# Will this change to a Trainium2 kernel pass its check?

The kernel runs 3 model parts in a row (gpt2xl, stablelm, starcoder3) on the 8 cores of one Trainium2 chip. It is written with Tile and Bass and kept as a source tree under src/, which a build step joins into one file. The check builds it, runs it in the instruction-level simulator with the race detector on, and compares the outputs with a reference. The source before the change passes.

## The change

~~~diff
--- a/src/chain.py
+++ b/src/chain.py
@@ -33,7 +33,8 @@
     yield Urgent(2)
     yield from s("proj0", projection.add(p.wo, p.own[0]))
     p.small.groups.flip()
-    yield from s("ln2_0", p.norm2[0].run(p.own[0].x1, small.groups, p.head, 3))
+    p.small.tails.flip()
+    yield from s("ln2_0", p.norm2[0].run(p.own[0].x1, small, p.head, 3))
     p.head.close()
     p.mlp = [mlp.Mlp(k, c, p.w, n, p.small.later) for c, n in zip(CHUNKS, p.norm2)]
     middle = p.middle = Middle(p)
@@ -45,14 +46,13 @@
     yield from pause(0.9 * EXCHANGE)
     p.small.later.flip()
     yield from s("up0", p.mlp[0].up())
+    yield Mark("up0")
     yield from s("down0", p.mlp[0].down(middle.finish.sum.turn_done))
     yield Mark("down0")
     yield from pause(0.7 * SUM)
     yield Urgent(2)
     yield from s("norm2", middle.finish.add())
-    k.stream.issue(*p.w2.rest_loads(), after=middle.finish.sum.wait)
     yield from s("norm2", p.stable.run(middle.finish.y, small, middle.exchange, middle.norm))
-    middle.exchange.send(middle.rows)
     yield Mark("norm2")
     yield Urgent(False)
     p.w3, p.cache = load3.Weights(k), Cache(k)
@@ -77,5 +77,5 @@
         finish.sum.join(add, 0)
         projection = p.projection[1]
         projection.sum.join(add, add.add(projection.sum.moves(projection.part)))
-        self.rows1, self.norm, self.rows = (add.add(m) for m in (p.norm2[1].moves(), p.stable.moves(), finish.store()))
+        self.norm = add.add(p.stable.moves())
 
--- a/src/common/groups.py
+++ b/src/common/groups.py
@@ -1,5 +1,5 @@
 from src.common.norms import rsqrt
-from src.common.types import ALU, F32, PARTS
+from src.common.types import ALU, BF16, F32, PARTS
 def averager(k, name, n, weight, double=None):
     tile = k.arena.tile(name, [PARTS, PARTS], F32)
     k.nc.gpsimd.tensor_scalar_mul(tile[:], k.consts.same_token(n)[:], weight)
@@ -23,6 +23,24 @@
     nc.vector.scalar_tensor_tensor(out[:, 1:2], out[:, 0:1], out[:, 0:1], ps[:, 1:2], op0=ALU.mult, op1=ALU.subtract, reverse1=True)
     rsqrt(k, out[:, 2:3], out[:, 1:2], eps, name)
     return out
+class Tails:
+    def __init__(self, k, name, n):
+        self.k, self.n = k, n
+        self.tile = k.arena.tile(name, [PARTS, PARTS], BF16)
+        self.pick = k.arena.tile("pick_" + name, [PARTS, n], BF16)
+    def prepare(self):
+        self.k.nc.gpsimd.memset(self.tile[:], 0.0)
+        self.k.nc.gpsimd.tensor_copy(self.pick[:], self.k.consts.same_token(self.n)[:, 0 : self.n])
+    def place(self, pieces):
+        for rows, at, source in pieces:
+            count, width = source.shape[1:]
+            out = self.tile[rows, at : at + count * width].rearrange("p (a i) -> p a i", a=count)
+            self.k.nc.vector.tensor_copy(out, source)
+    def turn(self, out, gain, bias):
+        k, width = self.k, out.shape[-1]
+        ps = k.arena.flip(F32)
+        k.nc.tensor.matmul(ps[:, 0:width], self.tile[:], self.pick[:, 0:width], start=True, stop=True)
+        k.nc.vector.tensor_scalar(out, ps[:, 0:width], gain, bias, op0=ALU.mult, op1=ALU.add)
 def scale_shift(k, out, x, gain, bias, temp):
     shape = list(x.shape)
     k.nc.vector.tensor_tensor(temp, x, gain.unsqueeze(2).to_broadcast(shape), ALU.mult)
--- a/src/common/vectors.py
+++ b/src/common/vectors.py
@@ -6,7 +6,7 @@
     def add(self, key, *sources):
         self.index[key], at = self.count, 0
         for src in sources:
-            width = src.shape[0]
+            width = src.shape[0] * (src.shape[1] if len(src.shape) > 1 else 1)
             self.loads.append((self.count, 1, at, width, src.unsqueeze(0)))
             at += width
         self.count += 1
@@ -19,7 +19,11 @@
             self.loads.append((self.count + full, 1, 0, rest, vector[full * PARTS : length].unsqueeze(0)))
         self.count += full + (rest > 0)
     def load(self):
-        return Load([self.raw], [(self.raw[row : row + rows, at : at + width], src) for row, rows, at, width, src in self.loads])
+        pairs = []
+        for row, rows, at, width, src in self.loads:
+            out = self.raw[row : row + rows, at : at + width]
+            pairs.append((out.rearrange("r (a i) -> r a i", i=src.shape[-1]) if len(src.shape) > 2 else out, src))
+        return Load([self.raw], pairs)
     def clear(self):
         assert self.count <= PARTS
         self.raw = self.k.arena.tile(self.name + "_rows", [self.count, PARTS], BF16)
@@ -39,27 +43,20 @@
 class GroupVectors:
     def __init__(self, k, name, width):
         self.k, self.name, self.width, self.sources = k, name, width, {}
-        self.blocks, self.rest = divmod(width, PARTS)
+        self.blocks = width // PARTS
     def add(self, key, vector):
         self.sources[key] = vector.rearrange("(g c) -> g c", g=4)
     def load(self):
         self.raw = self.k.arena.tile(self.name + "_rows", [4 * len(self.sources), self.width], BF16)
         return Load([self.raw], [(self.raw[4 * i : 4 * i + 4, :], src) for i, src in enumerate(self.sources.values())])
     def flip(self):
-        k, nc, n = self.k, self.k.nc, len(self.sources)
-        count = self.blocks + (self.rest > 0)
+        k, nc, n, count = self.k, self.k.nc, len(self.sources), self.blocks
         self.tile = k.arena.tile(self.name, [PARTS, n, count, 4], F32)
         ps = k.arena.flip()
-        view = ps[:, 0 : count * 4 * n].rearrange("p (b i g) -> p i b g", b=count, i=n)
         for b in range(count):
-            size = PARTS if b < self.blocks else self.rest
             at = b * 4 * n
-            nc.tensor.transpose(ps[:size, at : at + 4 * n], self.raw[:, b * PARTS : b * PARTS + size], k.consts.ident[: 4 * n, : 4 * n])
-        nc.vector.tensor_copy(self.tile[:, :, 0 : self.blocks, :], view[:, :, 0 : self.blocks, :])
-        if self.rest:
-            nc.vector.tensor_copy(self.tile[: self.rest, :, self.blocks, :], view[: self.rest, :, self.blocks, :])
+            nc.tensor.transpose(ps[:, at : at + 4 * n], self.raw[:, b * PARTS : (b + 1) * PARTS], k.consts.ident[: 4 * n, : 4 * n])
+        nc.vector.tensor_copy(self.tile[:], ps[:, 0 : count * 4 * n].rearrange("p (b i g) -> p i b g", b=count, i=n))
     def main(self, key):
-        return self.tile[:, list(self.sources).index(key), 0 : self.blocks, :].rearrange("p b g -> p (b g)")
-    def tail(self, key):
-        return self.tile[: self.rest, list(self.sources).index(key), self.blocks, :]
+        return self.tile[:, list(self.sources).index(key)].rearrange("p b g -> p (b g)")
 
--- a/src/filler.py
+++ b/src/filler.py
@@ -21,7 +21,7 @@
         yield from s("qkv1", qkv.project_qk(k, SECOND, att.qk, h, heads, (part,)))
     yield from order
     yield Mark("queries")
-    k.stream.issue(p.small.later.load(), *p.w.up_loads(), after=p.projection[0].sum.wait)
+    k.stream.issue(*p.w.up_loads(), p.small.later.load(), after=p.projection[0].sum.wait)
     yield Urgent(True)
     yield from s("max1", maxima.scores(SECOND.tiles, range(OWN_HEADS)))
     yield 0, 1200
@@ -31,7 +31,9 @@
     p.w2 = load2.Weights(k)
     k.stream.issue(*p.w.down_loads(), *p.w2.main_loads(), *p.small.last_loads(), after=p.norm2[0].wait)
     projection = p.projection[1]
+    yield Until("up0")
     yield from s("mix1", attend.Mix(k, SECOND, heads, projection.place).run(lead=3))
+    k.stream.issue(*p.w2.rest_loads())
     yield Urgent(False)
     yield Until("down0")
     yield from s("proj1", projection.project(p.wo))
@@ -41,11 +43,12 @@
     yield Until("own1")
     yield from s("proj1", projection.add(p.wo, p.own[1]))
     k.stream.issue(*p.w2.down_loads(), after=projection.sum.wait)
-    yield from s("ln2_1", p.norm2[1].run(p.own[1].x1, small.groups, p.middle.exchange, p.middle.rows1))
     yield Until("norm2")
     p.middle.exchange.close()
-    p.tail = tail.Tail(p)
-    p.tail.exchange.open()
+    end = p.tail = tail.Tail(p)
+    end.exchange.open()
+    yield from s("ln2_1", p.norm2[1].run(p.own[1].x1, small, end.exchange, end.rows1))
+    end.exchange.send(end.rows0)
     yield Mark("tail")
     yield Urgent(False)
     yield from pause(1.1 * EXCHANGE)
@@ -53,7 +56,7 @@
     p.mlp[1].prepare()
     yield from s("up1", p.mlp[1].up())
     yield Mark("up1")
-    finish, end = p.last_finish, p.tail
+    finish = p.last_finish
     yield from s("down1", p.mlp[1].down(finish.sum.turn_done, scalar_only=True))
     yield from pause(0.6 * SUM)
     yield Until("scores3")
--- a/src/gpt2xl/norm2.py
+++ b/src/gpt2xl/norm2.py
@@ -1,58 +1,49 @@
 from src.common.exchange import gather
-from src.common.groups import averager, combine, moments, scale_shift
+from src.common.groups import Tails, averager, combine, moments, scale_shift
 from src.common.norms import normalize, split
-from src.common.types import ALU, BF16, CORES, F32, PARTS
+from src.common.types import BF16, CORES, F32, PARTS
 from src.common.weave import pe
 from src.gpt2xl.config import BLOCKS, COL, EPS, MAIN_KT, TAIL
 class Norm2:
     def __init__(self, k, chunk):
         self.k, self.chunk, tile = k, chunk, k.arena.tile
-        n = chunk.n
-        self.own = tile(chunk.name("h2_own"), [PARTS, MAIN_KT, n], BF16)
-        self.own_tail = tile(chunk.name("h2_own_tail"), [TAIL, 4, n], BF16)
-        self.h = tile(chunk.name("h2"), [PARTS, CORES, MAIN_KT, n], BF16)
-        self.tail = tile(chunk.name("h2_tail"), [PARTS, CORES, n], BF16)
+        self.own = tile(chunk.name("h2_own"), [PARTS, MAIN_KT + 1, chunk.n], BF16)
+        self.h = tile(chunk.name("h2"), [PARTS, CORES, MAIN_KT + 1, chunk.n], BF16)
+        self.tails = Tails(k, chunk.name("tails"), chunk.n)
     def prepare(self):
         chunk = self.chunk
         self.avg = averager(self.k, chunk.name("avg"), chunk.n, 1.0 / chunk.groups)
-        self.k.nc.gpsimd.memset(self.tail[4 * TAIL : PARTS], 0.0)
-    def run(self, x1, vec, exchange, group):
+        self.tails.prepare()
+    def run(self, x1, small, exchange, group):
         k, chunk = self.k, self.chunk
         m = k.arena.tile("ln2_m", [PARTS, 2], F32)
         moments(k, m, split(x1, chunk.width, COL), "ln2_bn")
         yield 0, 500 + 500 * chunk.pieces
         stats = combine(k, [(self.avg, m)], EPS, "ln2")
-        rows = k.arena.tile("ln2_rows", [PARTS, 2 * COL], BF16)
-        normalize(k, rows[:, 0 : chunk.width], x1[:], stats[:, 0:1], stats[:, 2:3])
+        rows = k.arena.tile("ln2_rows", [PARTS, 2 * COL], BF16)[:, 0 : chunk.width]
+        normalize(k, rows, x1[:], stats[:, 0:1], stats[:, 2:3])
         yield 100, 1800 + 300 * chunk.pieces
-        self.flip(rows, vec)
+        self.flip(rows, small)
         yield pe(PARTS, 4 * chunk.pieces), 0
         self.wait = exchange.send(group)
-    def flip(self, rows, vec):
-        k, nc, n, pieces, groups = self.k, self.k.nc, self.chunk.n, self.chunk.pieces, self.chunk.groups
+    def flip(self, rows, small):
+        k, nc, n, pieces = self.k, self.k.nc, self.chunk.n, self.chunk.pieces
         kts = lambda ap: ap.rearrange("p (b a) n -> p b a n", a=pieces) if len(ap.shape) == 3 else ap.rearrange("p (b a) -> p b a", a=pieces)
-        gains = [(vec.main("gpt2xl_" + key), vec.tail("gpt2xl_" + key)) for key in ("g_m", "b_m")]
+        gain, bias = (small.groups.main("gpt2xl_" + key) for key in ("g_m", "b_m"))
+        ends = rows.rearrange("p (a c) -> p a c", c=COL)[:, :, COL - TAIL : COL]
+        group = lambda g: slice(g * n, (g + 1) * n)
+        self.tails.place([(group(g), g * pieces * TAIL, ends[group(g)]) for g in range(self.chunk.groups)])
         for a in range(pieces):
             ps = k.arena.flip()
-            for b in range(BLOCKS + 1):
-                width = PARTS if b < BLOCKS else TAIL
-                nc.tensor.transpose(ps[:width, b * PARTS : (b + 1) * PARTS], rows[:, a * COL + b * PARTS : a * COL + b * PARTS + width], k.consts.ident[:])
+            for b in range(BLOCKS):
+                nc.tensor.transpose(ps[:, b * PARTS : (b + 1) * PARTS], rows[:, a * COL + b * PARTS : a * COL + (b + 1) * PARTS], k.consts.ident[:])
             temp = k.arena.tile("ln2_temp", [PARTS, MAIN_KT, 32], F32)
             flat = temp[:].rearrange("p k n -> p (k n)")[:, 0 : BLOCKS * PARTS].rearrange("p (k n) -> p k n", n=n)
             main = ps[:, 0 : BLOCKS * PARTS].rearrange("p (k n) -> p k n", n=n)
-            out, gain, bias = (kts(x)[:, :, a] for x in (self.own[:], gains[0][0], gains[1][0]))
-            scale_shift(k, out, main, gain, bias, flat)
-            small = slice(0, TAIL)
-            tail = ps[small, BLOCKS * PARTS : 4 * PARTS].rearrange("p (g n) -> p g n", n=n)
-            temp = k.arena.tile("ln2_tail_temp", [TAIL, PARTS], F32)
-            out, gain, bias = (kts(x)[:, :, a] for x in (self.own_tail[:], gains[0][1], gains[1][1]))
-            scale_shift(k, out, tail, gain, bias, temp[:].rearrange("p (g n) -> p g n", n=n))
+            scale_shift(k, kts(self.own[:, 0:MAIN_KT])[:, :, a], main, kts(gain)[:, :, a], kts(bias)[:, :, a], flat)
+        self.tails.turn(self.own[:, MAIN_KT, :], small.tails.col("g_m"), small.tails.col("b_m"))
     def moves(self):
-        flat = lambda ap: ap.rearrange("p k n -> p (k n)")
-        return [
-            gather(self.h[:].rearrange("p r k n -> p r (k n)"), flat(self.own[:]), "R p f -> S p R f"),
-            gather(self.tail[0 : 4 * TAIL], self.own_tail[:], "R i G n -> S (G i) R n"),
-        ]
+        return [gather(self.h[:].rearrange("p r k n -> p r (k n)"), self.own[:].rearrange("p k n -> p (k n)"), "R p f -> S p R f")]
     def moving(self, kt):
-        return self.h[:, :, kt, :] if kt < MAIN_KT else self.tail[:]
+        return self.h[:, :, kt, :]
 
--- a/src/gpt2xl/plan.py
+++ b/src/gpt2xl/plan.py
@@ -20,12 +20,12 @@
         Item("ln1_sums", 2, F32, "ln1", "ln1"),
         Item("hT0", KT * 256, BF16, "ln1", "qkv0"),
         Item("h1_every", KT * 512, BF16, "ln1", "qkv1"),
-        Item("hT1", KT * 512, BF16, "qkv1", "max1"),
+        Item("hT1", KT * 512, BF16, "qkv1", "up0"),
         Item("h1_own", KT * 64, BF16, "ln1", "qkv1"),
         Item("w_qk", KT * 2 * OWN_COLS, BF16, "ln1", "qkv1"),
         Item("w_shared", KT * PARTS, BF16, "ln1", "qkv1"),
         Item("w_shared_q", KT * HD, BF16, "ln1", "qkv1"),
-        Item("w_v", KT * OWN_COLS, BF16, "ln1", "max1"),
+        Item("w_v", KT * OWN_COLS, BF16, "ln1", "up0"),
         *[Item("own_" + n, w, F32, "ln1", "qkv1") for n, w in (("ranks", 8), ("rank", 1), ("row", 1), ("step", 2))],
         Item("shared_v", 6 * HD, BF16, "qkv0", "proj1"),
         Item("own_stats", 8, F32, "qkv1", "proj1"),
@@ -33,7 +33,7 @@
         Item("own_pt", 6 * HD, BF16, "qkv1", "proj1"),
         Item("own_kv1", CHUNKS[1].n, BF16, "qkv0", "qkv1"),
         Item("wo_own", 2 * D, BF16, "ln1", "proj1"),
-        Item("wo_shared", D, BF16, "ln1", "ln2_1"),
+        Item("wo_shared", D, BF16, "ln1", "proj1"),
         Item("w_up_tail", UP, BF16, "qkv0", "up1"),
         Item("w_down_last", D, BF16, "qkv0", "att3"),
         Item("b_down", D, BF16, "qkv0", "out3"),
@@ -50,14 +50,13 @@
         Item("ln2_power", 1, F32, "qkv1", "ln2_1", bufs=2),
         Item("ln2_rows", 2 * COL, BF16, "qkv1", "ln2_1"),
         Item("ln2_temp", MAIN_KT * 32, F32, "qkv1", "ln2_1"),
-        Item("ln2_tail_temp", PARTS, F32, "qkv1", "ln2_1"),
     ]
     out += [Item(f"w_up{b}", 4 * UP, BF16, "qkv0", "up1") for b in range(3)]
     out += [Item(f"w_down{i}", 2 * D, BF16, "qkv0", "att3") for i in range(3)]
     return out + [Item("q_all", OWN_HEADS * T, BF16, "ln1", "att1"), *[Item(f"k{h}", T, BF16, "ln1", "att1") for h in range(OWN_HEADS)]]
 LIVES = (
-    (("qkv0", "qkv1"), "qkv1", ("qkv1", "proj1"), ("qkv1", "max1"), ("ln1", "att1"), ("max1", "down0"), ("att1", "proj1"), ("proj1", "down2"), "ln1", ("max1", "proj1")),
-    (("att1", "proj1"), "ln2_1", ("proj1", "out3"), ("proj1", "down2"), ("max1", "up1"), ("up1", "att3"), ("up1", "out3"), ("att3", "out3"), "max1", ("gate2", "out3")),
+    (("qkv0", "qkv1"), "qkv1", ("qkv1", "proj1"), ("qkv1", "max1"), ("ln1", "up0"), ("up0", "att1"), ("att1", "proj1"), ("proj1", "down2"), "ln1", ("max1", "proj1")),
+    (("att1", "proj1"), "proj1", ("proj1", "out3"), ("proj1", "down2"), ("max1", "up1"), ("up1", "att3"), ("up1", "out3"), ("att3", "out3"), "max1", ("ln2_1", "out3")),
 )
 def of_chunk(c, proj, summed, x1, own, every, hidden, part, y0, oparts, parts):
     n = c.n
@@ -65,9 +64,8 @@
         ("avg", PARTS, F32, "ln1", own[1]), ("xg_own", c.width, BF16, "ln1", summed), ("x1", c.width, F32, *x1),
         ("mix_shared", n, BF16, "ln1", summed), ("mask_own", c.tokens, BF16, "ln1", "proj1"), ("own_keys", c.tokens, F32, "ln1", "qkv0"),
         ("own_query", 1, F32, "ln1", "qkv0"), ("own_q", n, BF16, "qkv0", "proj1"),
-        ("all_kv", CORES * n, BF16, "ln1", "proj1"), ("own_h", KT * n, BF16, "ln1", "qkv1"), ("h2_own", MAIN_KT * n, BF16, *own),
-        ("h2_own_tail", 4 * n, BF16, *own), ("h2", CORES * MAIN_KT * n, BF16, *every),
-        ("h2_tail", CORES * n, BF16, "ln1", every[1]), ("hidden", len(UP_TILES) * c.tokens, BF16, *hidden),
+        ("all_kv", CORES * n, BF16, "ln1", "proj1"), ("own_h", KT * n, BF16, "ln1", "qkv1"), ("h2_own", KT * n, BF16, *own),
+        ("h2", CORES * KT * n, BF16, *every), ("tails", PARTS, BF16, "ln1", own[1]), ("pick_tails", n, BF16, "ln1", own[1]), ("hidden", len(UP_TILES) * c.tokens, BF16, *hidden),
         ("part", c.turns * D, BF16, *part), ("y0", c.width, BF16, *y0), ("parts", CORES * c.width, BF16, *parts),
     ]
     rows += [(name, c.turns * PARTS, BF16, "ln1", proj[1]) for name in ("mix_pair", "mix_third")]
--- a/src/phases.py
+++ b/src/phases.py
@@ -1,5 +1,5 @@
 ORDER = (
-    "ln1", "qkv0", "qkv1", "max1", "att1", "down0", "proj1", "ln2_1", "gate2", "down2", "up1", "norm3", "down1b",
+    "ln1", "qkv0", "qkv1", "max1", "up0", "att1", "proj1", "ln2_1", "gate2", "down2", "up1", "norm3", "down1b",
     "qkv3", "att3", "out3", "end",
 )
 INDEX = {name: i for i, name in enumerate(ORDER)}
--- a/src/program.py
+++ b/src/program.py
@@ -33,7 +33,7 @@
         self.wo = load.Out(k)
         self.own = [load.OwnRows(k, c) for c in CHUNKS]
         qk, value, shared, query = self.att.loads()
-        k.stream.issue(qk, shared, value, self.wo.load(), query, small.groups.load(), *(o.load() for o in self.own))
+        k.stream.issue(qk, shared, value, self.wo.load(), query, small.groups.load(), small.tails.load(), *(o.load() for o in self.own))
         norm.prepare()
         heads = self.heads = qkv.Heads(k)
         self.shared = SharedHead(k)
--- a/src/small.py
+++ b/src/small.py
@@ -7,7 +7,8 @@
 from src.starcoder3.load import Small
 def items():
     return [
-        Item("vec_groups_rows", g.COL, BF16, "ln1", "att1"), Item("vec_groups", 64, F32, "ln1", "up1"),
+        Item("vec_groups_rows", g.COL, BF16, "ln1", "att1"), Item("vec_groups", 48, F32, "ln1", "up1"),
+        Item("vec_tails_rows", PARTS, BF16, "ln1", "att1"), Item("vec_tails", 2, F32, "ln1", "gate2"),
         Item("vec_later_rows", PARTS, BF16, "ln1", "att1"), Item("vec_later", 34, F32, "ln1", "down1b"),
         Item("vec_groups3_rows", c.COL, BF16, "ln1", "down2"), Item("vec_groups3", 32, F32, "ln1", "down1b"),
     ]
@@ -21,20 +22,22 @@
         later = self.later = Vectors(k, "vec_later")
         later.add_all("b_up", ins["gpt2xl_b_up"], g.UP)
         later.add("b_up_last", *[ins["gpt2xl_b_up"][g.UP - g.UP_TILES[-1] : g.UP]] * (PARTS // g.UP_TILES[-1]))
+        tails = self.tails = Vectors(k, "vec_tails")
+        ends = lambda vector: vector.rearrange("(g c) -> g c", g=4)[:, g.COL - g.TAIL : g.COL]
         for key in ("g_m", "b_m"):
             groups.add("gpt2xl_" + key, ins["gpt2xl_" + key][:])
+            tails.add(key, ends(ins["gpt2xl_" + key][:]))
             vector = ins["stablelm_" + key]
             groups.add("stablelm_" + key, vector[0 : s.PREV])
             at = s.PREV + 3 * PARTS
             later.add_all(key + "_dup", vector[s.PREV : at], 3 * PARTS)
-            later.add(key + "_dup16", vector[at : at + s.TAIL])
-            later.add(key + "_dup48", vector[at + s.TAIL : s.D])
+            later.add(key + "_tails", ends(vector[0 : s.PREV]), vector[at : s.D])
         groups3 = self.groups3 = GroupVectors(k, "vec_groups3", c.COL)
         for key in ("g_a", "b_a"):
             vector = ins["starcoder3_" + key]
             groups3.add(key, vector[0 : c.PREV])
             later.add_all(key + "_dup", vector[c.PREV : c.D], c.D - c.PREV)
-        for part in (first, later):
+        for part in (first, later, tails):
             part.clear()
         self.rows3 = Small(k)
     def last_loads(self):
--- a/src/stablelm/norm.py
+++ b/src/stablelm/norm.py
@@ -1,21 +1,19 @@
 from src.common.exchange import gather
-from src.common.groups import averager, combine, moments, scale_shift
+from src.common.groups import Tails, averager, combine, moments, scale_shift
 from src.common.norms import normalize
-from src.common.types import ALU, BF16, CORES, F32, PARTS
+from src.common.types import BF16, CORES, F32, PARTS
 from src.common.weave import pe
 from src.stablelm.config import BLOCKS, D, EPS, MAIN_KT, OWN, PREV_COL, SLOT, SPLIT, TAIL
 class Norm:
     def __init__(self, k):
         self.k, tile = k, k.arena.tile
-        self.own = tile("h2s_own", [PARTS, MAIN_KT, OWN], BF16)
-        self.tail = tile("h2s_tail", [TAIL, 4, OWN], BF16)
-        self.dup16 = tile("h2s_dup16", [TAIL, OWN], BF16)
-        self.dup48 = tile("h2s_dup48", [SPLIT, OWN], BF16)
-        self.h = tile("h2s", [PARTS, CORES, MAIN_KT, OWN], BF16)
-        self.mixed = tile("h2s_mixed", [PARTS, CORES, OWN], BF16)
+        self.own = tile("h2s_own", [PARTS, MAIN_KT + 1, OWN], BF16)
+        self.h = tile("h2s", [PARTS, CORES, MAIN_KT + 1, OWN], BF16)
+        self.tails = Tails(k, "n2_tails", SLOT)
     def prepare(self):
         self.avg_a = averager(self.k, "avg2_a", SLOT, SPLIT / D, double=slice(0, 2 * SLOT))
         self.avg_b = averager(self.k, "avg2_b", SLOT, (PREV_COL - SPLIT) / D, double=slice(0, SLOT))
+        self.tails.prepare()
     def run(self, y0, small, exchange, group):
         k, tile = self.k, self.k.arena.tile
         a, b = tile("n2_a", [PARTS, 2], F32), tile("n2_b", [PARTS, 2], F32)
@@ -31,27 +29,21 @@
         self.wait = exchange.send(group)
     def flip(self, rows, small):
         k, nc, vec, groups = self.k, self.k.nc, small.later, small.groups
+        group = lambda g: slice(g * SLOT, (g + 1) * SLOT)
+        end = rows[:, PREV_COL - TAIL : PREV_COL].unsqueeze(1)
+        pieces = [(group(g), g * TAIL, end[group(g)]) for g in range(4)]
+        pieces += [(group(0), 4 * TAIL, end[group(0)]), (group(1), 5 * TAIL, rows[group(1), 0:SPLIT].unsqueeze(1))]
+        self.tails.place(pieces)
         ps = k.arena.flip()
-        for b in range(BLOCKS + 1):
-            width = PARTS if b < BLOCKS else TAIL
-            nc.tensor.transpose(ps[:width, b * PARTS : (b + 1) * PARTS], rows[:, b * PARTS : b * PARTS + width], k.consts.ident[:])
+        for b in range(BLOCKS):
+            nc.tensor.transpose(ps[:, b * PARTS : (b + 1) * PARTS], rows[:, b * PARTS : (b + 1) * PARTS], k.consts.ident[:])
         main = ps[:, 0 : BLOCKS * PARTS].rearrange("p (k j) -> p k j", j=SLOT)[:, :, 0:OWN]
-        low = slice(0, TAIL)
-        tail = ps[low, BLOCKS * PARTS : 4 * PARTS].rearrange("p (g j) -> p g j", j=SLOT)[:, :, 0:OWN]
-        temp = lambda rows, n: k.arena.tile("n2_temp", [rows, 12, OWN], F32)[:, 0:n, :]
-        scale_shift(k, self.own[:, 0:12, :], main, groups.main("stablelm_g_m"), groups.main("stablelm_b_m"), temp(PARTS, 12))
-        scale_shift(k, self.own[:, 12:MAIN_KT, :], main[:, 0:12:4, :], vec.cols("g_m_dup", 3), vec.cols("b_m_dup", 3), temp(PARTS, 3))
-        scale_shift(k, self.tail[:], tail, groups.tail("stablelm_g_m"), groups.tail("stablelm_b_m"), temp(TAIL, 4))
-        for out, x, key, part in ((self.dup16, tail[:, 0, :], "dup16", low), (self.dup48, main[0:SPLIT, 1, :], "dup48", slice(0, SPLIT))):
-            nc.vector.tensor_scalar(out[:], x, vec.col("g_m_" + key, 0, part), vec.col("b_m_" + key, 0, part), op0=ALU.mult, op1=ALU.add)
+        temp = lambda n: k.arena.tile("n2_temp", [PARTS, 12, OWN], F32)[:, 0:n, :]
+        scale_shift(k, self.own[:, 0:12, :], main, groups.main("stablelm_g_m"), groups.main("stablelm_b_m"), temp(12))
+        scale_shift(k, self.own[:, 12:MAIN_KT, :], main[:, 0:12:4, :], vec.cols("g_m_dup", 3), vec.cols("b_m_dup", 3), temp(3))
+        self.tails.turn(self.own[:, MAIN_KT, :], vec.col("g_m_tails"), vec.col("b_m_tails"))
     def moves(self):
-        at = 4 * TAIL
-        return [
-            gather(self.h[:].rearrange("p r k n -> p r (k n)"), self.own[:].rearrange("p k n -> p (k n)"), "R p f -> S p R f"),
-            gather(self.mixed[0:at], self.tail[:], "R i G n -> S (G i) R n"),
-            gather(self.mixed[at : at + TAIL], self.dup16[:], "R p n -> S p R n"),
-            gather(self.mixed[at + TAIL : PARTS], self.dup48[:], "R p n -> S p R n"),
-        ]
+        return [gather(self.h[:].rearrange("p r k n -> p r (k n)"), self.own[:].rearrange("p k n -> p (k n)"), "R p f -> S p R f")]
     def moving(self, kt):
-        return self.h[:, :, kt, :] if kt < MAIN_KT else self.mixed[:]
+        return self.h[:, :, kt, :]
 
--- a/src/stablelm/plan.py
+++ b/src/stablelm/plan.py
@@ -1,29 +1,27 @@
 from src.common.arena import Item
 from src.common.types import BF16, CORES, F32, PARTS
-from src.stablelm.config import BLOCKS_OUT, COL, D, HID, MAIN_KT, OWN, PREV_COL, T, TILES
+from src.stablelm.config import BLOCKS_OUT, COL, D, HID, MAIN_KT, OWN, PREV_COL, SLOT, T, TILES
 def items():
     out = [
         Item("avg2_a", PARTS, F32, "ln1", "ln2_1"),
         Item("avg2_b", PARTS, F32, "ln1", "ln2_1"),
         Item("x2", COL, BF16, "ln1", "down1b"),
-        Item("n2_rows", PREV_COL, BF16, "down0", "ln2_1"),
-        Item("n2_temp", 12 * OWN, F32, "down0", "ln2_1"),
-        Item("h2s_own", MAIN_KT * OWN, BF16, "down0", "gate2"),
-        Item("h2s_tail", 4 * OWN, BF16, "down0", "gate2"),
-        Item("h2s_dup16", OWN, BF16, "down0", "gate2"),
-        Item("h2s_dup48", OWN, BF16, "down0", "gate2"),
-        Item("h2s", CORES * MAIN_KT * OWN, BF16, "max1", "gate2"),
-        Item("h2s_mixed", CORES * OWN, BF16, "max1", "gate2"),
+        Item("n2_rows", PREV_COL, BF16, "att1", "ln2_1"),
+        Item("n2_temp", 12 * OWN, F32, "att1", "ln2_1"),
+        Item("h2s_own", (MAIN_KT + 1) * OWN, BF16, "att1", "gate2"),
+        Item("h2s", CORES * (MAIN_KT + 1) * OWN, BF16, "max1", "gate2"),
+        Item("n2_tails", PARTS, BF16, "ln1", "ln2_1"),
+        Item("pick_n2_tails", SLOT, BF16, "ln1", "ln2_1"),
         Item("w_in2_dup", 3 * 2 * HID, BF16, "proj1", "gate2"),
         Item("w_in2_mixed", 2 * HID, BF16, "proj1", "gate2"),
         Item("tanh2", T, F32, "ln2_1", "gate2", bufs=2),
         Item("silu2", T, F32, "ln2_1", "gate2", bufs=2),
         Item("hidden2", (TILES + 1) * T, BF16, "proj1", "down2"),
         Item("part2", CORES * BLOCKS_OUT * OWN, BF16, "gate2", "norm3"),
-        Item("parts2", CORES * BLOCKS_OUT * OWN + 8, BF16, "gate2", "norm3"),
+        Item("parts2", CORES * BLOCKS_OUT * OWN + 8, BF16, "ln2_1", "norm3"),
         Item("y1", COL, BF16, "down2", "qkv3"),
     ]
-    out += [Item(f"w_in2_{b}", 4 * 2 * HID, BF16, ("att1", "att1", "down0")[b], "gate2") for b in range(3)]
+    out += [Item(f"w_in2_{b}", 4 * 2 * HID, BF16, ("up0", "up0", "att1")[b], "gate2") for b in range(3)]
     out += [Item(f"w_down2_{i}", 3 * D, BF16, "ln2_1", "down2") for i in range(2)]
-    return out + [Item("n2_" + n, s, F32, "down0", "ln2_1") for n, s in (("bn", 12), ("a", 2), ("b", 2), ("stats", 4), ("stats_power", 1))]
+    return out + [Item("n2_" + n, s, F32, "att1", "ln2_1") for n, s in (("bn", 12), ("a", 2), ("b", 2), ("stats", 4), ("stats_power", 1))]
 
--- a/src/starcoder3/plan.py
+++ b/src/starcoder3/plan.py
@@ -17,12 +17,12 @@
         Item("n3_rows", PREV // 4, BF16, "down2", "down1b"),
         Item("n3_temp", 16 * ODD, F32, "down2", "down1b"),
         Item("h3_own", KT * ODD, BF16, "down2", "qkv3"),
-        Item("h3_every", CORES * KT * ODD, BF16, "gate2", "qkv3"),
+        Item("h3_every", CORES * KT * ODD, BF16, "ln2_1", "qkv3"),
         Item("h3", KT * SLOT, BF16, "down2", "qkv3"),
         Item("qkv_own", IN_COL, BF16, "down2", "att3"),
-        Item("q_rows", CORES * QC, BF16, "gate2", "att3"),
-        Item("k_rows", CORES * KC, BF16, "gate2", "att3"),
-        Item("v_new", 4 * CORES * KC, BF16, "gate2", "att3"),
+        Item("q_rows", CORES * QC, BF16, "ln2_1", "att3"),
+        Item("k_rows", CORES * KC, BF16, "ln2_1", "att3"),
+        Item("v_new", 4 * CORES * KC, BF16, "ln2_1", "att3"),
         Item("q_t", (HEADS + KV) * 4, BF16, "down1b", "att3"),
         Item("q_pad", PAIRS * SLOT, BF16, "ln1", "att3"),
         Item("p3", TILES * PARTS + 4, BF16, "down1b", "att3", bufs=2),
@@ -32,7 +32,7 @@
         Item("sums3", 8, F32, "down1b", "att3", bufs=2),
         Item("mix3", PARTS, BF16, "down1b", "att3", bufs=2),
         Item("mix3_own", HEADS * SEQS, BF16, "down2", "out3"),
-        Item("mix3_every", CORES * HEADS * SEQS, BF16, "gate2", "out3"),
+        Item("mix3_every", CORES * HEADS * SEQS, BF16, "ln2_1", "out3"),
         Item("mix3_t", HEADS * SLOT, BF16, "out3", "out3"),
         Item("x3", OUT_COL, BF16, "ln1", "out3"),
         Item("y2_own", OUT_COL, BF16, "down2", "end"),
--- a/src/tail.py
+++ b/src/tail.py
@@ -13,7 +13,8 @@
         self.attend = Attend(k, p.pad, p.cache, self.new)
         self.share, self.store = out3.Share(k, self.attend.own), out3.Store(k)
         finish = p.last_finish = Finish(k, CHUNKS[1], p.own[1], p.w, p.small.rows3.ones)
-        self.exchange = add = Exchange(k, p.finish2.sum.moves(p.mlp2.part), p.norm3.moves(), p.finish2.store())
+        self.exchange = add = Exchange(k, p.finish2.sum.moves(p.mlp2.part), p.norm3.moves(), p.finish2.store(), stream="tail")
+        self.rows1, self.rows0 = add.add(p.norm2[1].moves()), add.add(p.middle.finish.store())
         self.queries, self.mix, self.out = (add.add(m) for m in (self.new.moves, self.share.moves, self.store.moves))
         p.finish2.sum.join(add, 0)
         p.finish2.sum.prepare()
~~~

## Review

The change moves two groups, rows1 and rows0, from the middle exchange to the tail exchange, and filler.py opens the tail exchange after mark norm2. How does src/common/exchange.py number groups, semaphores, triggers and the stream argument?

~~~text
$ cat -n src/common/exchange.py | sed -n '1,46p'
1	from src.common.types import CORES
2	GROUPS = [list(range(CORES))]
3	EXCHANGE = 10000
4	SUM = 9000
5	class Move:
6	    def __init__(self, form, out, src, pattern, **sizes):
7	        self.form, self.out, self.src, self.pattern = form, out, src, pattern
8	        self.sizes = dict(sizes)
9	        if form != "repeat":
10	            self.sizes["S"] = CORES
11	    def issue(self, cc, sem):
12	        return cc.remote_dma_broadcast_einops(self.out, self.src, remote_sem=sem, sizes=self.sizes or None, **{self.form: self.pattern})
13	def gather(out, src, pattern, **sizes):
14	    return Move("repeat", out, src, pattern, **sizes)
15	def scatter(out, src, pattern, **sizes):
16	    return Move("rearrange", out, src, pattern, **sizes)
17	class Exchange:
18	    def __init__(self, k, *groups, stream=None):
19	        self.k, self.stream, self.groups = k, stream, [list(g) for g in groups]
20	    def add(self, moves):
21	        self.groups.append(list(moves))
22	        return len(self.groups) - 1
23	    def open(self):
24	        outs = [m.out for g in self.groups for m in g]
25	        self.block = self.k.tc.collective(replica_groups=GROUPS, shared_outs=outs, sems=len(self.groups), stream=self.stream)
26	        self.cc = self.block.__enter__()
27	        self.totals, self.left = [0] * len(self.groups), [list(g) for g in self.groups]
28	        self.triggers = [[] for _ in self.groups]
29	        return self
30	    def push(self, group, count):
31	        for move in self.left[group][:count]:
32	            traced = self.k.nc.cur_bb.bb.instructions
33	            before = len(traced)
34	            self.totals[group] += move.issue(self.cc, self.cc.sems[group])
35	            self.triggers[group] += [one.name for one in traced[before:] if "RemoteDMABroadcast" in type(one).__name__]
36	        self.left[group] = self.left[group][count:]
37	    def read_on_arrival(self, group, reader):
38	        assert self.triggers[group]
39	        for name in self.triggers[group]:
40	            self.k.tc.declare_no_dep(reader.ins, name, reason="the arrivals cover this core's part")
41	    def send(self, group=0):
42	        self.push(group, len(self.left[group]))
43	        return self.cc.wait_inc(self.cc.sems[group], self.totals[group], acquire=[m.out for m in self.groups[group]])
44	    def close(self):
45	        assert not any(self.left)
46	        self.block.__exit__(None, None, None)
~~~

exchange.py line 25 hands the stream name to the library. Where does lib/concourse define collective, its streams, its semaphores and its shared outputs?

~~~text
$ grep -rnE 'def collective|stream.*(sem|queue)|class .*[Cc]ollective|shared_outs' lib/concourse
(library or docs, not printed)
~~~

The grep pointed to TileCollectiveContext at lib/concourse/tile.py line 603. What does the class say of barriers, streams and reuse of semaphores when a block is entered and left?

~~~text
$ cat -n lib/concourse/tile.py | sed -n '603,682p'
(library or docs, not printed)
~~~

The plan items that the change edits take their first and last phase from src/phases.py. How does src/common/arena.py place items by those lives?

~~~text
$ cat -n src/common/arena.py | sed -n '1,53p'
1	from random import Random
2	from src.common.types import BANK, BF16, F32, PARTS, size_of
3	from src.phases import INDEX
4	LIMIT = 207 * 1024
5	class Item:
6	    def __init__(self, name, elements, dtype, first, last, bufs=1):
7	        self.name, self.bufs = name, bufs
8	        self.each = (elements * size_of(dtype) + 31) // 32 * 32
9	        self.nbytes = self.each * bufs
10	        self.first, self.last = INDEX[first], INDEX[last]
11	def meet(a, b):
12	    return a.first <= b.last and b.first <= a.last
13	def first_fit(items):
14	    offsets, done, height = {}, [], 0
15	    for it in items:
16	        at = 0
17	        for other in sorted((o for o in done if meet(o, it)), key=lambda o: offsets[o.name]):
18	            if at + it.nbytes <= offsets[other.name]:
19	                break
20	            at = max(at, offsets[other.name] + other.nbytes)
21	        offsets[it.name] = at
22	        height = max(height, at + it.nbytes)
23	        done.append(it)
24	    return height, offsets
25	def place(items):
26	    items, noise, lowest = sorted(items, key=lambda i: i.name), Random(1), None
27	    for attempt in range(400):
28	        weight = (1, 2, 4, 8, 16, 64)[attempt % 6]
29	        spread = 0.0 if attempt < 6 else 0.4
30	        keys = {i.name: -(i.last - i.first + weight) * i.nbytes * (1 + spread * noise.random()) for i in items}
31	        height, offsets = first_fit(sorted(items, key=lambda i: (keys[i.name], i.name)))
32	        if height <= LIMIT:
33	            return offsets
34	        lowest = min(lowest or height, height)
35	    raise AssertionError(f"the plan needs {lowest} bytes a partition")
36	class Arena:
37	    def __init__(self, tc, stack, items):
38	        self.items = {i.name: i for i in items}
39	        assert len(self.items) == len(items)
40	        self.offsets = place(items)
41	        self.pool = stack.enter_context(tc.sbuf_pool(name="arena", bufs=1))
42	        self.psum = stack.enter_context(tc.psum_pool(name="psum", bufs=2))
43	    def tile(self, name, shape, dtype):
44	        item, elements = self.items[name], 1
45	        for d in shape[1:]:
46	            elements *= d
47	        used = (elements * size_of(dtype) + 31) // 32 * 32
48	        assert used == item.each or (used < item.each and item.bufs == 1), (name, shape)
49	        return self.pool.tile(list(shape), dtype, name=name, tag=name, bufs=item.bufs, offset=self.offsets[name])
50	    def acc(self, dtype=F32):
51	        return self.psum.tile([PARTS, BANK // size_of(dtype)], dtype, name="acc", tag="acc", bufs=6)
52	    def flip(self, dtype=BF16):
53	        return self.psum.tile([PARTS, BANK // size_of(dtype)], dtype, name="flip" + str(size_of(dtype)), tag="flip", bufs=2)
~~~

The marks are part of what decides which process traces next. How does src/common/weave.py pick the next process, and what do Urgent, Until and pause do to the trace order?

~~~text
$ cat -n src/common/weave.py | sed -n '1,52p'
1	CLOCK = 1.95
2	def pe(columns, count=1):
3	    return count * max(columns / CLOCK, 30)
4	class Mark:
5	    def __init__(self, name):
6	        self.name = name
7	class Until(Mark):
8	    pass
9	class Urgent:
10	    def __init__(self, level):
11	        self.level = int(level)
12	def run(*stages):
13	    for stage in stages:
14	        for _ in stage:
15	            pass
16	def pause(wait):
17	    yield 0, wait
18	def turn(thread, marks):
19	    while True:
20	        step = next(thread["stage"], None)
21	        if step is None:
22	            thread["done"] = True
23	            return None
24	        if isinstance(step, Until):
25	            if step.name not in marks:
26	                thread["until"] = step.name
27	                return None
28	        elif isinstance(step, Mark):
29	            marks.add(step.name)
30	        elif isinstance(step, Urgent):
31	            thread["level"] = step.level
32	        else:
33	            return step
34	def interleave(*threads):
35	    now, marks = 0, set()
36	    state = [dict(stage=t, ready=0, until=None, level=0, done=False) for t in threads]
37	    while state:
38	        free = [s for s in state if s["until"] is None or s["until"] in marks]
39	        assert free, [s["until"] for s in state]
40	        ready = [s for s in free if s["ready"] <= now]
41	        if not ready:
42	            now = min(s["ready"] for s in free)
43	            continue
44	        pick = max(ready, key=lambda s: s["level"])
45	        pick["until"] = None
46	        step = turn(pick, marks)
47	        if pick["done"]:
48	            state.remove(pick)
49	        elif step:
50	            now += step[0]
51	            pick["ready"] = now + step[1]
52	    return now
~~~

filler.py now issues rest_loads before it waits for mark down0, while hidden0 ends in att1. Which tiles do main_loads, rest_loads and down_loads fill?

~~~text
$ cat -n src/stablelm/load.py | sed -n '1,43p'
1	from src.common.stream import Load
2	from src.common.types import BF16, PARTS
3	from src.stablelm.config import BLOCKS, D, HALF, HID, PREV, PREV_COL, TAIL, TILES
4	class Weights:
5	    def __init__(self, k):
6	        self.k = k
7	    def rows(self, kt, i, cols):
8	        if kt < 4 * BLOCKS:
9	            return self.main[kt // 4][:, kt % 4, i, cols]
10	        return self.dup[:, kt - 4 * BLOCKS, i, cols] if kt < 4 * BLOCKS + 3 else self.mixed[:, i, cols]
11	    def _inputs(self):
12	        return [self.k.ins["stablelm_" + n] for n in ("w_gate", "w_up")]
13	    def main_loads(self):
14	        out = []
15	        self.main = [self.k.arena.tile(f"w_in2_{b}", [PARTS, 4, 2, HID], BF16) for b in range(BLOCKS)]
16	        for b in range(BLOCKS):
17	            src = [w[0:PREV, :].rearrange("(g c) n -> c g n", g=4)[b * PARTS : (b + 1) * PARTS] for w in self._inputs()]
18	            out.append(Load([self.main[b]], [(self.main[b][:, :, i, :], src[i]) for i in range(2)]))
19	        return out
20	    def rest_loads(self):
21	        tile, ws, pairs = self.k.arena.tile, self._inputs(), []
22	        self.dup = tile("w_in2_dup", [PARTS, 3, 2, HID], BF16)
23	        self.mixed = tile("w_in2_mixed", [PARTS, 2, HID], BF16)
24	        dup = [w[PREV : PREV + 3 * PARTS, :].rearrange("(b p) n -> p b n", p=PARTS) for w in ws]
25	        out = [Load([self.dup], [(self.dup[:, :, i, :], dup[i]) for i in range(2)])]
26	        for i, w in enumerate(ws):
27	            for g in range(4):
28	                end = (g + 1) * PREV_COL
29	                pairs.append((self.mixed[g * TAIL : (g + 1) * TAIL, i, :], w[end - TAIL : end, :]))
30	            pairs.append((self.mixed[4 * TAIL : PARTS, i, :], w[PREV + 3 * PARTS : D, :]))
31	        return out + [Load([self.mixed], pairs)]
32	    def down_loads(self):
33	        w, out = self.k.ins["stablelm_w_down"], []
34	        self.down = [self.k.arena.tile(f"w_down2_{i}", [PARTS, 3, D], BF16) for i in range(2)]
35	        self.k.nc.gpsimd.memset(self.down[1][HALF:PARTS, 2, :], 0.0)
36	        for i in range(2):
37	            full = 3 if i == 0 else TILES - 3
38	            a = 3 * i * PARTS
39	            pairs = [(self.down[i][:, 0:full, :], w[a : a + full * PARTS, :].rearrange("(m p) c -> p m c", p=PARTS))]
40	            if i == 1:
41	                pairs.append((self.down[1][0:HALF, 2, :], w[TILES * PARTS : HID, :]))
42	            out.append(Load([self.down[i]], pairs))
43	        return out
~~~

The item hidden0 gets the life up0 to att1. When does src/gpt2xl/mlp.py allocate, write and read hidden and part?

~~~text
$ cat -n src/gpt2xl/mlp.py | sed -n '1,49p'
1	from src.common.matmul import product
2	from src.common.weave import pe
3	from src.common.types import ACT, BF16, CORES, PARTS
4	from src.gpt2xl.config import COL, D, MAIN_KT, UP_TILES
5	class Mlp:
6	    def __init__(self, k, chunk, w, norm, vec):
7	        self.k, self.chunk, self.w, self.norm, self.vec = k, chunk, w, norm, vec
8	        self.hidden = k.arena.tile(chunk.name("hidden"), [PARTS, len(UP_TILES), chunk.tokens], BF16)
9	        self.part = k.arena.tile(chunk.name("part"), [PARTS, chunk.turns, D], BF16)
10	    def prepare(self):
11	        self.k.nc.vector.memset(self.hidden[:, 6, :], 0.0)
12	    def up(self):
13	        k, nc, n = self.k, self.k.nc, self.chunk.tokens
14	        order = dict(r=CORES, t=self.chunk.turns)
15	        yield from self.last_tile()
16	        for m in range(len(UP_TILES) - 1):
17	            ps = k.arena.acc()
18	            cols = slice(m * PARTS, (m + 1) * PARTS)
19	            operands = [(self.w.up_rows(kt)[:, cols], self.norm.moving(kt)) for kt in range(MAIN_KT + 1)]
20	            yield from product(k, ps[:, :n], operands, 1024 // n)
21	            out = self.hidden[:, m, :].rearrange("p (t r q) -> p t r q", **order)
22	            source = ps[:, :n].rearrange("p (r q t) -> p t r q", **order)
23	            nc.scalar.activation(out, source, ACT.Gelu_apprx_tanh, bias=self.vec.col("b_up", m))
24	    def last_tile(self):
25	        k, nc, turns, (*full, size) = self.k, self.k.nc, self.chunk.turns, UP_TILES
26	        quarters = PARTS // size
27	        ps, first, n, cores = k.arena.acc(), len(full) * PARTS, self.chunk.tokens // quarters, CORES // quarters
28	        for kt in range(MAIN_KT + 1):
29	            for c in range(quarters):
30	                tokens = self.norm.moving(kt)[:, c * cores : (c + 1) * cores]
31	                out, weights = ps[c * size : (c + 1) * size, 0:n], self.w.up_rows(kt)[:, first : first + size]
32	                nc.tensor.matmul(out, weights, tokens, start=kt == 0, stop=kt == MAIN_KT)
33	            if kt % 4 == 3 or kt == MAIN_KT:
34	                yield 1.5 * pe(n, 4), 0
35	        for c in range(quarters):
36	            rows, mine = slice(c * size, (c + 1) * size), slice(c * cores, (c + 1) * cores)
37	            out = self.hidden[rows, len(full), :].rearrange("p (t r q) -> p t r q", r=CORES, t=turns)[:, :, mine]
38	            source = ps[rows, 0:n].rearrange("p (r q t) -> p t r q", r=cores, t=turns)
39	            nc.scalar.activation(out, source, ACT.Gelu_apprx_tanh, bias=self.vec.col("b_up_last", 0, rows))
40	    def down(self, done, scalar_only=False):
41	        k, nc = self.k, self.k.nc
42	        for t in range(self.chunk.turns):
43	            for i, a in enumerate(range(0, D, COL)):
44	                ps = k.arena.acc()
45	                rows = range(len(UP_TILES))
46	                yield from product(k, ps[:, 0:COL], [(self.hidden[:, m, t * PARTS : (t + 1) * PARTS], self.w.down_rows(m)[:, a : a + COL]) for m in rows], 7)
47	                copy = nc.scalar.copy if scalar_only or i % 2 else nc.vector.tensor_copy
48	                copy(self.part[:, t, a : a + COL], ps[:, 0:COL])
49	            yield from done(self.part, t)
~~~

stablelm/load.py lines 20 to 31 show that rest_loads fills w_in2_dup and w_in2_mixed, and mlp.py line 46 reads hidden in down. Does mix1 finish tracing after down0, given the steps in src/gpt2xl/attend.py?

~~~text
$ cat -n src/gpt2xl/attend.py | sed -n '30,102p'
30	        for t, (_, low) in enumerate(self.waiting):
31	            nc.tensor.transpose(ps[0:32, t * PARTS : (t + 1) * PARTS], low[:], k.consts.ident[:])
32	        self.waiting = []
33	        even = heads.all_q[heads.max_rows(0, 32), 0:OWN_HEADS:2, first : first + n]
34	        nc.scalar.copy(even, ps[0:32, 0:n].unsqueeze(1).to_broadcast([32, 2, n]))
35	        nc.vector.tensor_copy(heads.q[1][heads.max_rows(1, 32), first : first + n], ps[0:32, 0:n])
36	        yield pe(PARTS, n // PARTS), 0
37	class Mix:
38	    def __init__(self, k, chunk, heads, place):
39	        self.k, self.chunk, self.heads, self.place = k, chunk, heads, place
40	        self.last, self.turn, self.count = chunk.tiles[-1], 0, len(chunk.tiles)
41	    def scores(self, h, j):
42	        k, nc, c, chunk, heads = self.k, self.k.nc, self.k.consts, self.chunk, self.heads
43	        q0 = max(chunk.start, j * PARTS)
44	        n = chunk.end - q0
45	        diagonal = j * PARTS >= chunk.start
46	        ps = k.arena.flip(F32) if self.turn % 2 else k.arena.acc()
47	        self.turn += 1
48	        nc.tensor.matmul(ps[:, :n], heads.k[h][:, j * PARTS : (j + 1) * PARTS], heads.q[h][:, q0 : chunk.end], start=True, stop=not diagonal)
49	        if diagonal:
50	            nc.tensor.matmul(ps[:, :PARTS], c.ident[:], c.mask_kq[:], start=False, stop=True)
51	        p = k.arena.tile("prob", [PARTS, WIDE], BF16)
52	        nc.scalar.activation(p[:, :n], ps[:, :n], ACT.Exp, scale=SCALE)
53	        return p, q0, n
54	    def values(self, h, j, p, q0):
55	        tiles = self.chunk.tiles
56	        if j == 0:
57	            self.out = self.k.arena.acc()[:, 0 : self.count * (HD + 2)].rearrange("p (t e) -> p t e", t=self.count)
58	        for i in tiles:
59	            if i >= j:
60	                at, start, stop = i * PARTS - q0, j == 0 and i == tiles[0], j == i == tiles[-1]
61	                self.k.nc.tensor.matmul(self.out[:, i - tiles[0], 0 : HD + 1], p[:, at : at + PARTS], self.heads.v[:, j, h, 0 : HD + 1], start=start, stop=stop)
62	    def normalize(self, h):
63	        k, nc, n = self.k, self.k.nc, self.count
64	        if h != 1:
65	            wide = 2 if h == 0 else 1
66	            self.rows = k.arena.tile(("mix_rows_pair", "mix_rows_third")[h // 2], [PARTS, n, wide, HD], BF16)
67	        rec = k.arena.tile("rec", [PARTS, n], F32)
68	        nc.vector.reciprocal(rec[:], self.out[:, :, HD])
69	        nc.vector.tensor_tensor(self.rows[:, :, h % 2, :], self.out[:, :, 0:HD], rec[:].unsqueeze(2).to_broadcast([PARTS, n, HD]), ALU.mult)
70	    def finish(self, part, rows):
71	        k, nc, chunk = self.k, self.k.nc, self.chunk
72	        ps, parts = k.arena.flip(), (PARTS, HD)[part]
73	        for t in range(self.count):
74	            nc.tensor.transpose(ps[0:parts, t * PARTS : (t + 1) * PARTS], rows[:, t].rearrange("p h e -> p (h e)"), k.consts.ident[:])
75	        at = 0
76	        for first, _, count in chunk.ranges:
77	            source = ps[0:parts, at : at + CORES * count].rearrange("p (s j) -> p s j", s=CORES)
78	            (nc.scalar.copy if part else nc.vector.tensor_copy)(*self.place(part, source, first, count))
79	            at += CORES * count
80	    def run(self, lead=1):
81	        steps = [(h, j) for h in range(OWN_HEADS) for j in range(self.last + 1)]
82	        yield 0, 800
83	        ahead, due = [self.scores(*step) for step in steps[:lead]], []
84	        yield pe(WIDE), 0
85	        for i, (h, j) in enumerate(steps):
86	            if i + lead < len(steps):
87	                ahead.append(self.scores(*steps[i + lead]))
88	            p, q0, n = ahead.pop(0)
89	            yield pe(n), 350 + 0.35 * n
90	            self.values(h, j, p, q0)
91	            if j == self.last:
92	                self.normalize(h)
93	                if h >= OWN_HEADS - 2:
94	                    due.append((h - OWN_HEADS + 2, self.rows, i + 1))
95	            yield pe(n), 0
96	            last = i == len(steps) - 1
97	            while due and (due[0][2] <= i or last):
98	                part, ready, _ = due.pop(0)
99	                if part:
100	                    yield 0, 800
101	                self.finish(part, ready)
102	                yield pe(PARTS, self.count), 0
~~~

weave.py lines 34 to 52 pick the ready process with the highest level. Which chunk sizes, turns and tile counts in src/gpt2xl/config.py set the lengths of mix1 and down0?

~~~text
$ cat -n src/gpt2xl/config.py | sed -n '1,37p'
1	from src.common.types import ALL, CORES, PARTS
2	T, D, FF = 768, 1600, 6400
3	HEADS, HD = 25, 64
4	EPS = 1e-05
5	SCALE = 0.125
6	KT = 13
7	LAST = D - (KT - 1) * PARTS
8	OWN_HEADS = 3
9	OWN_COLS = OWN_HEADS * HD
10	SHARED = CORES * OWN_COLS
11	UP = FF // CORES
12	UP_TILES = [PARTS] * (UP // PARTS) + [UP % PARTS]
13	COL = 400
14	BLOCKS = 3
15	TAIL = COL - BLOCKS * PARTS
16	MAIN_KT = 4 * BLOCKS
17	SHARDS = {
18	    "gpt2xl_w_up": (None, ALL),
19	    "gpt2xl_b_up": (ALL,),
20	    "gpt2xl_w_down": (ALL, None),
21	}
22	class Chunk:
23	    def __init__(self, index, start, end, ranges):
24	        self.index, self.start, self.end, self.ranges = index, start, end, ranges
25	        self.tokens = end - start
26	        self.n = self.tokens // CORES
27	        self.tiles = range(start // PARTS, end // PARTS)
28	        self.groups = PARTS // self.n
29	        self.width = D // self.groups
30	        self.pieces = self.width // COL
31	        self.turns = self.n * CORES // PARTS
32	    def name(self, text):
33	        return f"{text}{self.index}"
34	CHUNKS = (
35	    Chunk(0, 0, 256, ((0, 0, 24), (24, 192, 8))),
36	    Chunk(1, 256, 768, ((0, 256, 64),)),
37	)
~~~

config.py and attend.py hold some of the step lengths of mix1; product in src/common/matmul.py gives some of those of down0. How many steps and which lengths does product yield?

~~~text
$ grep -rnE '.*' src/common/matmul.py
1:from src.common.weave import pe
2:def product(k, ps, operands, grain=4):
3:    end = len(operands) - 1
4:    for i, (stationary, moving) in enumerate(operands):
5:        k.nc.tensor.matmul(ps, stationary, moving, start=i == 0, stop=i == end)
6:        if i % grain == grain - 1 or i == end:
7:            yield pe(moving.free_size(), i % grain + 1), 0
8:class ColumnTiles:
9:    def __init__(self, k):
10:        self.k, self.sem, self.count = k, k.tc.alloc_semaphore("column_tiles"), 0
11:    def run(self, terms, width, tiles):
12:        k = self.k
13:        ps = k.arena.acc()
14:        self.count += 1
15:        with k.tc.tile_critical(name=f"column_tiles{self.count}", done={(self.sem, 1): [ps[:], *(t[:] for t in tiles)]}):
16:            for i, (stationary, moving) in enumerate(terms):
17:                for c in range(4):
18:                    columns = moving[:, c * width : min((c + 1) * width, moving.shape[-1])]
19:                    out = ps[c * 32 : (c + 1) * 32, 0 : columns.shape[-1]]
20:                    last = k.nc.tensor.matmul(out, stationary, columns, start=i == 0, stop=i == len(terms) - 1)
21:            last.then_inc(self.sem, 1)
22:        return ps
~~~

src/common/arena.py line 49 gives each tile an explicit offset, so two tiles can hold the same bytes. Which lines of docs/ tell what Tile does when such tiles overlap and an older one is read after a write to the newer one?

~~~text
$ grep -rnE 'offset=|overlap|stale|[Rr]eleased tile|another tensor' docs
(library or docs, not printed)
~~~

The grep pointed to docs/trainium-docs/programming-models/02-tile.md lines 48 to 56. What happens to an older tile that is used after the first write of an overlapping one?

~~~text
$ cat -n docs/trainium-docs/programming-models/02-tile.md | sed -n '46,66p'
(library or docs, not printed)
~~~

By 02-tile.md line 48, the first write of a tile placed by offset waits for the last use of those tiles that were written before it on the same bytes. Ring reuse and the byte total of the plan were not read and stay open. Do the changed lives, the separate stream and the selecting product pass the check?

## Verdict

1. The change turns LayerNorm tails by a selecting matmul, drops phase down0 and adds phase up0 before att1, issues rest_loads after mix1 and gives the tail exchange its own stream.
2. Selecting product: gpt2xl/config.py gives TAIL 16 and n 32 and 64. For GPT-2 XL, 64 columns are placed and the others are zero by memset; gain and bias pieces keep the old row order.
3. Bytes: arena.py lines 11 to 24 share bytes where phases do not meet. By weave.py, down0 ends near step 7 of the 18 of mix1, so hidden0 is read before rest_loads. finish.add writes y0, first in proj1, near step 13, while q and k are live until att1. By 02-tile.md line 48 a tile's first write waits for the last use of the tiles that were written before it on the same bytes. No read of mix1 takes y0 itself, but under `manual_schedule` a read can stand behind an instruction on its engine that does need y0, and the offsets were not read, so that no cycle arises is only likely.
4. Streams: previously the tail and middle collectives were in the same stream; now the tail's is a named one. By tile.py lines 623 to 630, a collective in a different stream over the same replica groups has separate barrier semaphores and a separate token. Order between the two is left to a ring slot or a kept semaphore taken by both, and to DMA queues used by both. The token does not make data ready; that is declared by acquire= or acquire_for_writing= of wait_inc, and exchange.py line 43 still acquires each group's outputs.
5. Open: the plan's total bytes and slot reuse in the ring. The weightiest risk is step 3; it likely costs only a wait.

Forecast: passes.

## The check

~~~text
tile_stack_gpt2xl_stablelm_starcoder3.py: 47 modules, 2210 lines
Relative error of output 0 in the simulator: 4.043e-03
Relative error of output 1 in the simulator: 5.678e-03
Relative error of output 2 in the simulator: 6.282e-03
1 passed
~~~

## What the pass rests on

The check passed, so the review was right in its answer, though plan bytes and ring slots stayed unread. This patch asks: what becomes of the readers of y0_every in the chain if the send of rows0 is traced after mark down2 instead of before mark tail?

In the changed filler.py, end.exchange.send(end.rows0) stands before Mark("tail"). chain.py waits Until("tail") at line 63 of the old source and then traces middle.finish.write and finish2.residual, which take middle.finish.every[0]. That order makes the shared DRAM buffer's arrival precede its readers. With the send moved behind Until("down2"), those readers are traced before the acquire of the buffer, since Mark("down2") comes after Mark("gate2"). Nothing then makes them wait for the arrivals, and they should take unwritten DRAM bytes.

~~~diff
--- a/src/filler.py
+++ b/src/filler.py
@@ -48,11 +48,11 @@
     end = p.tail = tail.Tail(p)
     end.exchange.open()
     yield from s("ln2_1", p.norm2[1].run(p.own[1].x1, small, end.exchange, end.rows1))
-    end.exchange.send(end.rows0)
     yield Mark("tail")
     yield Urgent(False)
     yield from pause(1.1 * EXCHANGE)
     yield Until("down2")
+    end.exchange.send(end.rows0)
     p.mlp[1].prepare()
     yield from s("up1", p.mlp[1].up())
     yield Mark("up1")
~~~

A bad read is likely: the build should accept the order, and the simulator should stop at a DMA that reads the shared DRAM buffer y0_every of chunk 0 before any arrival has written it, with an uninitialized message.

~~~text
tile_stack_gpt2xl_stablelm_starcoder3.py: 47 modules, 2210 lines
E   concourse.bass_interp.WorkerFailure: Worker process crashed during simulation: 1 (exit code 1), 2 (exit code 1), 3 (exit code 1), 4 (exit code 1), 5 (exit code 1), 6 (exit code 1), 7 (exit code 1), 8 (exit code 1)
E   Worker 1 raised bass_rust.NonfiniteError: y0_every0_0 has 307200 nan elements, 100%
E   caused by RuntimeError: in instruction I-2351: OpDebugInfo(OpDebugInfoData { op_name: None, tensorizer_id: None, filename: Some("tile_stack_gpt2xl_stablelm_starcoder3.py"), lineno: Some(1461), bass_funcname: Some("gpt2xl_finish__Finish.write"), kernel_name: Some("test_tile_stack_gpt2xl_stablelm_starcoder3:timed_kernel"), 
E   (The other workers' errors are in this exception's `raised`, and on stderr.)
1 failed
~~~

## Why

In the changed filler.py the send of group rows0 is traced before Mark("tail"), and chain.py traces Finish.write and finish2.residual after Until("tail"). Exchange.send issues the group's transfer and names its outputs in acquire=, so these later accesses to the shared buffer y0_every of chunk 0 wait for the arrivals. The change as given passed. With the whole send moved behind Until("down2"), the run failed at an instruction of Finish.write: worker 1 raised NonfiniteError, with 307200 nan elements, 100%, in y0_every0_0. The runs do not isolate the transfer from its acquire, nor the new tile lives, the named stream or the selecting product.

In these runs the kernel held with the send of chunk 0's y0 rows traced before their readers in chain.py, and failed with it traced after them.

Read before the verdict: src/common/exchange.py:1-46, lib/concourse/tile.py:603-682, src/common/arena.py:1-53, src/common/weave.py:1-52, src/stablelm/load.py:1-43, src/gpt2xl/mlp.py:1-49, src/gpt2xl/attend.py:30-102, src/gpt2xl/config.py:1-37, docs/trainium-docs/programming-models/02-tile.md:46-66.
